# Will this change to a Trainium2 kernel pass its check?

The kernel runs 3 model parts in a row (gemma1b, dsv2, olmo1) on the 8 cores of one Trainium2 chip. It is written with Tile and Bass and kept as a source tree under src/, which a build step joins into one file. The check builds it, runs it in the instruction-level simulator with the race detector on, and compares the outputs with a reference. The source before the change passes.

## The change

~~~diff
--- a/src/dsv2/inputs.py
+++ b/src/dsv2/inputs.py
@@ -22,13 +22,14 @@
     k.pool.wait(after)
     for name in ("d_gate", "d_up"):
         k.m["d_pad"] = k.pool.done(k.nc.gpsimd.memset(k.sb[name][:, 16 * FF : 16 * FF + PAD], 0.0))
-def load_down(k, after):
-    down, n = k.ins["dsv2_w_down"], HIDDEN[-1][1]
+def zero_down(k, after):
     k.pool.wait(after)
     for rows in (slice(32, 64), slice(64, 128)):
         k.pool.wait(k.pool.last)
-        zeros = k.m["d_down zeros"] = k.pool.done(k.nc.gpsimd.memset(k.sb["d_down"][rows, 5, :], 0.0))
+        k.m["d_down zeros"] = k.pool.done(k.nc.gpsimd.memset(k.sb["d_down"][rows, 5, :], 0.0))
+def load_down(k, after):
+    down, n = k.ins["dsv2_w_down"], HIDDEN[-1][1]
     for j in range(5):
         k.m.setdefault("d_down", []).append(k.stream.load(k.sb["d_down"][:, j : j + 1, :], tiles(down, j, j + 1), after))
-    k.m["d_down"].append(k.stream.load(k.sb["d_down"][0:n, 5, :], down[640:684, :], zeros))
+    k.m["d_down"].append(k.stream.load(k.sb["d_down"][0:n, 5, :], down[640:684, :], k.m["d_down zeros"]))
 
--- a/src/olmo1/project.py
+++ b/src/olmo1/project.py
@@ -8,6 +8,7 @@
     a = ts(dve, temp[:], k.c["ident"], k.g["cos"], ALU.mult)
     dve.wait(a)
     k.m["o_rot"] = stt(dve, sb.tiny("o_rot", [128, 128], BF)[:], k.c["swap128"], k.g["sin"], temp[:], ALU.mult, ALU.add)
+    k.pool.wait(k.pool.last)
     k.m["ones_f"] = k.pool.done(k.nc.gpsimd.memset(sb.tiny("ones_f", [128, 1], F32)[:], 1.0))
 def send(k):
     k.m["y1T"] = k.exchange.gather(k.sb["y1T"][:], k.sb["y1b"][:, :, 0:48], "R p m t -> S p R m t", after=[k.m["y1b", 0]])
--- a/src/schedule.py
+++ b/src/schedule.py
@@ -113,6 +113,7 @@
         fold.fold_tile(k, "wq", n + 3)
     late(0), late(1)
     fold.fold_lift(k)
+    d_inputs.zero_down(k, k.m["folded"])
     late(2)
     finish.start(k, 0, 7)
     late(3)
@@ -148,10 +149,12 @@
         for k0 in (4, 8, 12):
             d_inputs.load_up(k, "gate", k0, k0 + 4, k.m["yr", 0])
         return
-    for k0 in (0, 4, 8, 12):
-        d_inputs.load_up(k, "up", k0, k0 + 4, k.m["kvT", 1])
-    d_inputs.load_down(k, k.m["folded"])
-    k.m["kT free"] = k.m["up done", 2]
+    if part == 1:
+        for k0 in (0, 4, 8, 12):
+            d_inputs.load_up(k, "up", k0, k0 + 4, k.m["kvT", 1])
+        k.m["kT free"] = k.m["up done", 2]
+        return
+    d_inputs.load_down(k, k.m["xg", 0])
 def dsv2_attention(k):
     project.latents(k, 0, 4)
     project.rotate_keys(k, 0, 3)
@@ -189,6 +192,7 @@
     d_out.send(k, 0, 2)
     turn_keys(k, (0, 1), 1, 2, 3)
     d_out.w_o(k, 1, 5)
+    stream_for_mlp(k, 2)
     for chunk in (3, 4, 5):
         o_inputs.load_keys(k, chunk, k.m["d_out", 1] if chunk == 3 else k.m["keys read", chunk - 4])
     d_out.residual(k, 1, 5)
@@ -209,10 +213,9 @@
         for n in quads:
             d_mlp.down(k, g, n // 2, n % 2, banks[n], n % 2 == 1)
     d_out.token_scales(k, 0, 5)
-    up(0, 0), up(0, 1), up(0, 2)
-    d_out.token_scales(k, 1, 4)
     act_tables.use(k, "silu")
-    up(0, 3), up(0, 4), up(0, 5)
+    for j in range(6):
+        up(0, j)
     d_mlp.act(k, 0)
     up(1, 0)
     down(0, 0, 1, 2, 3, banks=(4, 5, 6, 7))
@@ -233,6 +236,7 @@
     up(1, 5)
     d_mlp.act(k, 1)
     act_tables.use(k, "exp")
+    d_out.token_scales(k, 1, 4)
     up(2, 0)
     o_project.center(k, 4)
     down(1, 0, 1)
~~~

## Review

The diff splits load_down in src/dsv2/inputs.py into zero_down and load_down and moves the calls inside src/schedule.py. This look reads src/schedule.py around the first two hunks: what stands before and after the new zero_down call, and what does stream_for_mlp hold?

~~~text
$ cat -n src/schedule.py | sed -n '84,163p'
84	        out.residual(k, g, (1, 6, 7)[g], 0)
85	    act_tables.use(k, "gelu")
86	def stream_for_dsv2(k):
87	    done = [k.m["x1", 2], k.m["y_attn"]]
88	    inputs.load_down(k, 0, 3, k.m["hT", 0])
89	    inputs.load_down(k, 3, 7)
90	    d_inputs.load_tiles(k, "w_q", 4, 16)
91	    d_inputs.load_tiles(k, "w_lift", 0, 4)
92	    d_inputs.load_tiles(k, "w_o", 0, 16)
93	    d_inputs.pad(k, done)
94	    d_inputs.load_up(k, "gate", 0, 4, done)
95	UP = ((0, 2), (1, 3))
96	def gemma1b_down(k, g, banks=(0, 1, 2)):
97	    for c in range(3):
98	        mlp.down_part(k, g, c, banks[c], c == 1)
99	def gemma1b_mlp(k):
100	    up = lambda g, j: mlp.up_tile(k, g, j, UP[j % 2])
101	    late = lambda j: mlp.late_tile(k, 2, j, UP[j % 2])
102	    for j in range(7):
103	        up(0, j)
104	        for i in {1: (0, 1), 2: (2, 3), 3: (4, 5), 4: (6, 7), 5: (8,)}.get(j, ()):
105	            fold.fold_tile(k, "wkv", i)
106	    for j in range(7):
107	        up(1, j)
108	        if j > 3:
109	            fold.fold_tile(k, "wq", j - 4)
110	    act_tables.use(k, "exp")
111	    for n, bank in enumerate((4, 5, 6, 7, 4, 5)):
112	        mlp.down_part(k, n // 3, n % 3, bank, n % 3 == 1)
113	        fold.fold_tile(k, "wq", n + 3)
114	    late(0), late(1)
115	    fold.fold_lift(k)
116	    late(2)
117	    finish.start(k, 0, 7)
118	    late(3)
119	    finish.end(k, 0, 4)
120	    late(4)
121	    finish.send(k, 0, 5)
122	    finish.start(k, 1, 6)
123	    late(5)
124	    finish.end(k, 1, 7)
125	    late(6)
126	    finish.send(k, 1, 4)
127	    act_tables.use(k, "gelu")
128	    mlp.late_act(k, 2)
129	    act_tables.use(k, "exp")
130	def queries(k, g, banks):
131	    for part, bank in zip((2, 0, 1), banks):
132	        project.query_tile(k, g, part, bank)
133	    project.rotate_queries(k, g, banks[0])
134	def lift_half(k, g, banks):
135	    a, b, c, d = banks
136	    lift.latent_squares(k, g)
137	    lift.keys(k, g, 0, a)
138	    lift.keys(k, g, 1, b)
139	    lift.latent_scales(k, g, c)
140	    lift.values(k, g, d)
141	    lift.scale_keys(k, g, 0, a)
142	    lift.scale_keys(k, g, 1, b)
143	def turn_keys(k, banks, *halves):
144	    for n in halves:
145	        o_keys.turn_half(k, n // 2, n % 2, banks[n % 2], n % 2 == 1)
146	def stream_for_mlp(k, part):
147	    if part == 0:
148	        for k0 in (4, 8, 12):
149	            d_inputs.load_up(k, "gate", k0, k0 + 4, k.m["yr", 0])
150	        return
151	    for k0 in (0, 4, 8, 12):
152	        d_inputs.load_up(k, "up", k0, k0 + 4, k.m["kvT", 1])
153	    d_inputs.load_down(k, k.m["folded"])
154	    k.m["kT free"] = k.m["up done", 2]
155	def dsv2_attention(k):
156	    project.latents(k, 0, 4)
157	    project.rotate_keys(k, 0, 3)
158	    queries(k, 0, (5, 6, 7))
159	    gemma1b_down(k, 2)
160	    finish.rows(k, 0, (3, 4))
161	    project.latents(k, 1, 4)
162	    project.rotate_keys(k, 1, 3)
163	    queries(k, 1, (5, 6, 7))
~~~

Lines 114 to 126 put fold.fold_lift before late(2), so zero_down moves to line 116, ahead of finish.start; lines 151 to 154 hold the old load_down call behind the loads of "up". Following the remaining hunks of the diff: in what order do w_o, stream_for_mlp, residual, token_scales and load_keys run from line 164 on?

~~~text
$ cat -n src/schedule.py | sed -n '164,243p'
164	    stream_for_mlp(k, 1)
165	    lift_half(k, 0, (4, 5, 2, 3))
166	    d_attend.scores(k, 0, 0, 6)
167	    d_attend.scores(k, 0, 1, 7)
168	    d_attend.softmax(k, 0, (6, 7))
169	    warm(k, 6, 0)
170	    d_attend.turn_probs(k, 0, 0, 2)
171	    d_attend.turn_probs(k, 0, 1, 3)
172	    d_attend.mix(k, 0, 0, 6)
173	    d_attend.mix(k, 0, 1, 7)
174	    lift_half(k, 1, (4, 5, 0, 1))
175	    for chunk, free in ((0, k.m["query", 1, 1]), (1, k.m["query", 1, 1]), (2, [k.m["kn", 1, 1], k.m["d_v", 1]])):
176	        o_inputs.load_keys(k, chunk, free)
177	    d_attend.scores(k, 1, 0, 4)
178	    d_attend.scores(k, 1, 1, 5)
179	    d_attend.softmax(k, 1, (4, 5))
180	    finish.start(k, 2, 0)
181	    finish.end(k, 2, 1)
182	    d_attend.turn_probs(k, 1, 0, 2)
183	    d_attend.turn_probs(k, 1, 1, 3)
184	    d_attend.mix(k, 1, 0, 6)
185	    d_attend.mix(k, 1, 1, 7)
186	    d_out.w_o(k, 0, 4)
187	    d_out.residual(k, 0, 4)
188	    turn_keys(k, (0, 1), 0)
189	    d_out.send(k, 0, 2)
190	    turn_keys(k, (0, 1), 1, 2, 3)
191	    d_out.w_o(k, 1, 5)
192	    for chunk in (3, 4, 5):
193	        o_inputs.load_keys(k, chunk, k.m["d_out", 1] if chunk == 3 else k.m["keys read", chunk - 4])
194	    d_out.residual(k, 1, 5)
195	    turn_keys(k, (6, 7), 4)
196	    d_out.send(k, 1, 2)
197	    turn_keys(k, (6, 7), 5)
198	    finish.rows(k, 1, (2, 3))
199	    o_project.prepare(k)
200	    d_mlp.zero_rows(k)
201	def stream_for_olmo1(k):
202	    for i in range(3):
203	        for k0 in (0, 8):
204	            o_inputs.load_projection(k, i, k0, k0 + 8, ())
205	    o_inputs.load_values(k, 2, k.m["keys read", 2])
206	def dsv2_mlp_and_olmo1(k):
207	    up = lambda g, j: d_mlp.up_tile(k, g, j, UP[j % 2])
208	    def down(g, *quads, banks=(0, 1, 2, 3)):
209	        for n in quads:
210	            d_mlp.down(k, g, n // 2, n % 2, banks[n], n % 2 == 1)
211	    d_out.token_scales(k, 0, 5)
212	    up(0, 0), up(0, 1), up(0, 2)
213	    d_out.token_scales(k, 1, 4)
214	    act_tables.use(k, "silu")
215	    up(0, 3), up(0, 4), up(0, 5)
216	    d_mlp.act(k, 0)
217	    up(1, 0)
218	    down(0, 0, 1, 2, 3, banks=(4, 5, 6, 7))
219	    turn_keys(k, (4, 5), 6, 7)
220	    o_inputs.load_values(k, 3, k.m["keys read", 3])
221	    up(1, 1)
222	    turn_keys(k, (4, 5), 8, 9)
223	    up(1, 2)
224	    d_mlp.finish(k, 0, 6)
225	    o_project.send(k)
226	    finish.rows(k, 2, (4, 5))
227	    up(1, 3)
228	    turn_keys(k, (6, 7), 10, 11)
229	    for part in (0, 1):
230	        o_inputs.load_values(k, part, k.m["keys read", part + 4])
231	    o_inputs.load_wo(k, k.m["y1b", 0])
232	    up(1, 4)
233	    up(1, 5)
234	    d_mlp.act(k, 1)
235	    act_tables.use(k, "exp")
236	    up(2, 0)
237	    o_project.center(k, 4)
238	    down(1, 0, 1)
239	    for i in range(3):
240	        o_project.project(k, i, 5)
241	    o_project.token_scales(k, 4)
242	    down(1, 2, 3)
243	    o_inputs.load_values(k, 4, k.m["y0_rows", 2].read)
~~~

The diff puts zero_down at line 116, the new load_down after w_o(k, 1, 5) at line 191, and token_scales(k, 1, 4) moving from line 213 to behind line 235, after d_mlp.act(k, 1). From these names: which lines of src/ place, write or read d_down, xg and the results of token_scales?

~~~text
$ grep -rnE 'd_down|"xg"|token_scales|"folded"|d_scale|zero_rows|mlp_scale|y_rms' src
src/olmo1/project.py:28:def token_scales(k, bank):
src/gemma1b/inputs.py:26:def load_down(k, k0, k1, after=()):
src/gemma1b/turn_x.py:31:def token_scales(k):
src/schedule.py:43:    turn_x.token_scales(k)
src/schedule.py:88:    inputs.load_down(k, 0, 3, k.m["hT", 0])
src/schedule.py:89:    inputs.load_down(k, 3, 7)
src/schedule.py:153:    d_inputs.load_down(k, k.m["folded"])
src/schedule.py:200:    d_mlp.zero_rows(k)
src/schedule.py:211:    d_out.token_scales(k, 0, 5)
src/schedule.py:213:    d_out.token_scales(k, 1, 4)
src/schedule.py:241:    o_project.token_scales(k, 4)
src/dsv2/inputs.py:25:def load_down(k, after):
src/dsv2/inputs.py:30:        zeros = k.m["d_down zeros"] = k.pool.done(k.nc.gpsimd.memset(k.sb["d_down"][rows, 5, :], 0.0))
src/dsv2/inputs.py:32:        k.m.setdefault("d_down", []).append(k.stream.load(k.sb["d_down"][:, j : j + 1, :], tiles(down, j, j + 1), after))
src/dsv2/inputs.py:33:    k.m["d_down"].append(k.stream.load(k.sb["d_down"][0:n, 5, :], down[640:684, :], zeros))
src/dsv2/mlp.py:6:    k.pe.wait(k.m["d_pad"], k.m[w], k.m["xg", h], k.banks.free[bank])
src/dsv2/mlp.py:11:def zero_rows(k):
src/dsv2/mlp.py:35:    k.pe.wait(k.m["d_down"], k.m["d_hid", g], k.banks.free[bank])
src/dsv2/mlp.py:39:            t = mm(k, y[:, s, :], sb["d_down"][:, j, 128 * m : 128 * m + 128], sb[f"d_hid{g}"][:, j, :], j == 0, j == 5, mark=j == 5)
src/dsv2/plan.py:6:        ("d_down", [128, 6, 2048], BF))
src/dsv2/fold.py:13:    dve.wait(k.m.get(f"d_{what}_raw"), k.m.get(("loaded", f"d_{what}_raw")), k.m["gains"], k.m.get("folded"))
src/dsv2/fold.py:22:    k.m["folded"] = k.m[f"d_{what}"] = a
src/dsv2/fold.py:42:    k.m["folded"] = t
src/dsv2/out.py:35:    k.m["xg", g] = k.exchange.gather(sb[f"xg{g}"].bitcast(I32)[:], sb["xg_src"].bitcast(I32)[:, g, :], "R p c -> S p R c", after=[a, k.m["xg_src", g], *before])
src/dsv2/out.py:36:def token_scales(k, g, bank):
src/dsv2/out.py:39:    k.dve.wait(k.m["xg", g])
~~~

The grep shows xg set at src/dsv2/out.py:35 and awaited at src/dsv2/mlp.py:6 and src/dsv2/out.py:39, and folded set at src/dsv2/fold.py:22 and 42. Following xg and token_scales into src/dsv2/out.py: is xg, 0 set before the new load_down, and what does token_scales write, in which bank, for whom?

~~~text
$ cat -n src/dsv2/out.py | sed -n '1,60p'
1	import concourse.bass as bass
2	from src.common.kit import ALU, F32, I32, X
3	from src.common.norms import over_tokens, squares
4	from src.common.ops import copy, mm, rsqrt, tt
5	from src.dsv2.config import YT
6	def _cols(g):
7	    return slice(128 * g, 128 * g + 128)
8	def w_o(k, g, bank):
9	    sb = k.sb
10	    k.pe.wait(k.m["d_mix", g], k.m["loaded", "d_wo"], k.banks.free[bank])
11	    for m in (0, 1):
12	        for j in range(16):
13	            k.m["d_out", g] = mm(k, k.banks.acc(bank, 128, 128, 128 * m), sb["d_wo"][:, j, 128 * m : 128 * m + 128],
14	                                 sb[f"d_mix{g}"][:, j // 2, j % 2, :], j == 0, j == 15, mark=j == 15)
15	def residual(k, g, bank):
16	    sb, dve = k.sb, k.dve
17	    shape = lambda a: a.rearrange("p (r o t) -> p r o t", r=8, o=1)
18	    dve.wait(k.m["d_out", g], k.m["gains"])
19	    for m in (0, 1):
20	        x = sb[f"yr{g}"][:, :, bass.ds((k.dve_pid * 2 + m) % YT, 1), :]
21	        a = tt(dve, shape(sb["x2"][:, m, _cols(g)]), shape(k.banks.acc(bank, 128, 128, 128 * m)), x, ALU.add)
22	    k.banks.free[bank] = k.m["x2", g] = a
23	    dve.wait(a)
24	    e = tt(dve, sb["xg_src"][:, g, 0:256].rearrange("p (m t) -> p m t", m=2), sb["x2"][:, :, _cols(g)], over_tokens(k.g["d_m"], 128), ALU.mult)
25	    k.m["xg_src", g] = e
26	    k.m["x2_sq", g] = squares(k, sb["x2"][:, :, _cols(g)], a, sb["x2_sq"][:, :, _cols(g)])
27	def send(k, g, bank):
28	    sb = k.sb
29	    k.pe.wait(k.m["x2_sq", g], k.m["ones"], k.banks.free[bank])
30	    for m in (0, 1):
31	        t = mm(k, k.banks.acc(bank, 128, 1), sb["x2_sq"][:, m, _cols(g)], sb["ones"][:, 0:1], m == 0, m == 1, mark=m == 1)
32	    k.dve.wait(t)
33	    a = k.banks.free[bank] = copy(k.dve, sb["xg_src"].bitcast(F32)[:, g, 128:129], k.banks.acc(bank, 128, 1))
34	    before = [k.m["y0b", 2]] if g else []
35	    k.m["xg", g] = k.exchange.gather(sb[f"xg{g}"].bitcast(I32)[:], sb["xg_src"].bitcast(I32)[:, g, :], "R p c -> S p R c", after=[a, k.m["xg_src", g], *before])
36	def token_scales(k, g, bank):
37	    sb = k.sb
38	    total, scale = sb.tiny(f"x2_total{g}", [128, 1], F32), sb.tiny(f"x2_scale{g}", [128, 1], F32)
39	    k.dve.wait(k.m["xg", g])
40	    parts = sb[f"xg{g}"].bitcast(F32)[:, :, 128:129].rearrange("p r c -> p c r")
41	    a = k.dve.done(k.nc.vector.tensor_reduce(out=total[:], in_=parts, axis=X, op=ALU.add))
42	    k.act.wait(a, k.m["eps"])
43	    a = rsqrt(k, scale[:], scale[:], total[:], 1.0 / 2048, sb["eps"][:])
44	    k.pe.wait(a, k.m["ident_f"], k.banks.free[bank])
45	    t = mm(k, k.banks.acc(bank, 128, 128), scale[:].to_broadcast([128, 128]), sb["ident_f"][:], True, True, mark=True)
46	    k.dve.wait(t)
47	    k.m["r2", g] = k.banks.free[bank] = copy(k.dve, sb["r2"][:, _cols(g)], k.banks.acc(bank, 128, 128))
~~~

The same grep shows src/dsv2/mlp.py:6 awaiting xg, line 35 awaiting d_down, and zero_rows at line 11. Following them: do up_tile, act, zero_rows or finish read what token_scales produces, and does any of them wait on a value that token_scales(k, 1, 4) sets before its new place?

~~~text
$ cat -n src/dsv2/mlp.py | sed -n '1,60p'
1	from src.common.kit import ACT, ALU
2	from src.common.ops import act_copy, activate, copy, mm, tt
3	from src.dsv2.config import FF, GROUPS, HIDDEN, half
4	def _product(k, g, j, w, bank):
5	    (_, n), (h, c0), h0 = GROUPS[g], half(g), HIDDEN[j][0]
6	    k.pe.wait(k.m["d_pad"], k.m[w], k.m["xg", h], k.banks.free[bank])
7	    for kt in range(16):
8	        t = mm(k, k.banks.acc(bank, 128, n), k.sb[w][:, FF * kt + h0 : FF * kt + h0 + 128], k.sb[f"xg{h}"][:, kt // 2, 128 * (kt % 2) + c0 : 128 * (kt % 2) + c0 + n],
9	               kt == 0, kt == 15, mark=kt == 15)
10	    return t
11	def zero_rows(k):
12	    for g in range(3):
13	        for rows in (slice(32, 64), slice(64, 128)):
14	            k.pool.wait(k.pool.last)
15	            k.m["d_zeros"] = k.pool.done(k.nc.gpsimd.memset(k.sb[f"d_hid{g}"][rows, 5, :], 0.0))
16	def up_tile(k, g, j, banks):
17	    sb, (c0, n), size = k.sb, GROUPS[g], HIDDEN[j][1]
18	    for w, bank, out in (("d_gate", banks[0], sb["d_a"]), ("d_up", banks[1], sb[f"d_hid{g}"])):
19	        t = _product(k, g, j, w, bank)
20	        k.dve.wait(t, k.m["r2", half(g)[0]], k.m.get("d_a free"), k.m["d_zeros"])
21	        k.m["d_ab", g] = k.banks.free[bank] = tt(k.dve, out[0:size, j, 0:n], k.banks.acc(bank, size, n), sb["r2"][0:size, c0 : c0 + n], ALU.mult)
22	def act(k, g):
23	    sb, n, size = k.sb, GROUPS[g][1], HIDDEN[-1][1]
24	    parts = ((slice(0, 128), slice(0, 5)), (slice(0, size), slice(5, 6)))
25	    k.act.wait(k.m["d_ab", g])
26	    for rows, tiles in parts:
27	        s = activate(k, sb["d_a"][rows, tiles, 0:n], sb["d_a"][rows, tiles, 0:n], ACT.Silu)
28	    k.dve.wait(s)
29	    for rows, tiles in parts:
30	        hid = sb[f"d_hid{g}"][rows, tiles, :]
31	        k.m["d_hid", g] = k.m["d_a free"] = tt(k.dve, hid, sb["d_a"][rows, tiles, 0:n], hid, ALU.mult)
32	def down(k, g, i, quad, bank, on_act):
33	    sb, n, src = k.sb, GROUPS[g][1], k.sb[f"d_y_src{g}"]
34	    y = k.banks.acc(bank, 128, 4 * n).rearrange("p (s t) -> p s t", s=4)
35	    k.pe.wait(k.m["d_down"], k.m["d_hid", g], k.banks.free[bank])
36	    for s in range(4):
37	        m = 2 * (4 * quad + s) + i
38	        for j in range(6):
39	            t = mm(k, y[:, s, :], sb["d_down"][:, j, 128 * m : 128 * m + 128], sb[f"d_hid{g}"][:, j, :], j == 0, j == 5, mark=j == 5)
40	    lane = k.act if on_act else k.dve
41	    lane.wait(t)
42	    out = src[:, 4 * quad : 4 * quad + 4, i, :]
43	    e = k.banks.free[bank] = act_copy(k, out, y) if on_act else copy(k.dve, out, y)
44	    k.m["d_y part", g, i, quad] = e
45	    if i and quad:
46	        parts = [k.m["d_y part", g, a, b] for a in (0, 1) for b in (0, 1)]
47	        k.m["d_y", g] = k.exchange.scatter(sb[f"d_y_dst{g}"][:], src[:], "R p S i t -> S p R i t", after=parts)
48	def finish(k, g, bank):
49	    sb, (c0, n) = k.sb, GROUPS[g]
50	    y = k.banks.acc(bank, 128, 2 * n)
51	    k.pe.wait(k.m["d_y", g], k.banks.free[bank])
52	    for r in range(8):
53	        t = mm(k, y, k.c["ident"], sb[f"d_y_dst{g}"][:, r, :, :], r == 0, r == 7, mark=r == 7)
54	    k.dve.wait(t)
55	    cols, y = slice(c0, c0 + n), y.rearrange("p (i t) -> p i t", i=2)
56	    k.m["y1b", g] = k.banks.free[bank] = tt(k.dve, sb["y1b"][:, :, cols], y, sb["x2"][:, :, cols], ALU.add)
~~~

Of r2, src/dsv2/mlp.py:20 waits for half(g)[0] alone, and line 21 reads r2 at columns c0 to c0 + n of GROUPS[g]; src/dsv2/out.py:47 writes r2 by halves of 128 columns. Both names come from src/dsv2/config.py: does group 1 lie in half 0, so that up(1, j) needs no second token_scales?

~~~text
$ cat -n src/dsv2/config.py | sed -n '1,40p'
1	TOKENS, D, FF = 256, 2048, 684
2	YT = 9
3	SCALE = 0.093819419
4	HIDDEN = [(128 * j, min(128, FF - 128 * j)) for j in range(6)]
5	PAD = 128 * 6 - FF
6	GROUPS = ((0, 48), (48, 80), (128, 128))
7	def half(g):
8	    return divmod(GROUPS[g][0], 128)
~~~

The new zero_down writes d_down after folded, and src/dsv2/plan.py:6 in the grep declares d_down with shape 128 by 6 by 2048. Following d_down to its declaration: where are its bytes placed, and which other tensors of that plan lie near it?

~~~text
$ cat -n src/dsv2/plan.py | sed -n '1,60p'
1	from src.common.kit import BF, F32
2	from src.dsv2.config import FF, GROUPS, PAD
3	def place(k):
4	    row = k.sb.row
5	    row("C", 0, ("d_wq", [128, 9, 384], BF), ("d_wkv", [128, 9, 192], BF), ("d_lift", [128, 4, 512], BF), ("d_wo", [128, 16, 256], BF),
6	        ("d_down", [128, 6, 2048], BF))
7	    row("C", 27264, ("d_wq_raw", [128, 16, 384], BF), ("d_wkv_raw", [128, 16, 192], BF))
8	    row("A", 0, ("d_gate", [128, 16 * FF + PAD], BF), ("d_up", [128, 16 * FF + PAD], BF))
9	    at = row("D", 43712, *((f"yr{h}", [128, 8, 11, 16], BF) for h in (0, 1)),
10	             *((f"kvT{h}", [128, 512], BF) for h in (0, 1)), *((f"kv_src{h}", [128, 64], BF) for h in (0, 1)),
11	             *((f"k_raw{h}", [128, 128], BF) for h in (0, 1)))
12	    at = row("D", at, ("qn", [128, 2, 256], BF), ("q_raw", [128, 256], BF), ("q_rot", [128, 256], BF), ("d_t1", [128, 128], F32),
13	        ("d_t2", [128, 128], F32), ("d_cosT", [128, 256], BF), ("d_sinT", [128, 256], BF), ("d_mix_src", [128, 2, 128], BF),
14	        ("k_rot", [128, 256], BF), ("kn", [128, 2, 256], BF), ("fold", [128, 384], F32))
15	    assert k.sb.at["fold"] == 58304 and at <= 60096
16	    row("D", 60096, ("x2", [128, 2, 256], F32))
17	    row("D", 0, ("lat_sq0", [128, 4, 128], BF), ("lat_r0", [128, 128], F32), ("d_prob0", [128, 2, 128], F32), ("d_probn0", [128, 2, 128], BF),
18	        ("d_probT0", [128, 2, 128], BF), ("d_v", [128, 2, 256], BF), ("d_mix0", [128, 8, 2, 128], BF))
19	    row("D", 8704, ("lat_sq1", [128, 4, 128], BF), ("lat_r1", [128, 128], F32), ("d_probn1", [128, 2, 256], BF), ("d_probT1", [128, 2, 256], BF))
20	    row("D", 13312, ("d_mix1", [128, 8, 2, 128], BF))
21	    row("D", 17408, ("xg1", [128, 8, 258], BF), ("d_prob1", [128, 2, 256], F32))
22	    row("D", 27136, ("xg0", [128, 8, 258], BF), ("xg_src", [128, 2, 258], BF))
23	    row("D", 12288, ("x2_sq", [128, 2, 256], BF))
24	    row("D", 0, ("r2", [128, 256], F32), ("d_a", [128, 6, 128], BF))
25	    row("D", 3584, ("y1_tok", [128, 2, 256], BF), *((f"d_hid{g}", [128, 6, n], BF) for g, (_, n) in enumerate(GROUPS)), ("y1b", [128, 2, 256], BF))
26	    row("D", 8704, *((f"d_y_src{g}", [128, 8, 2, n], BF) for g, (_, n) in enumerate(GROUPS)))
27	    for g, place_ in enumerate((58560, 43712, 32768)):
28	        row("D", place_, (f"d_y_dst{g}", [128, 8, 2, GROUPS[g][1]], BF))
29	    row("B", 24576, ("y1_all0", [128, 8, 256], BF), ("y1_all1", [128, 8, 256], BF))
~~~

GROUPS 0 and 1 end by column 128, so up(1, j) needs only r2 of half 0. plan.py:5-7 puts d_down tile 5 at C 43136 to 47232 (22656 + 5 x 4096), over d_wkv_raw, which ends at 45696. Following row C and the Pool engine: what else lies there, and which lines use k.pool?

~~~text
$ grep -rnE 'row\("C"|gpsimd|pool\.|^class |def (load|gather|scatter|wait|done|last|tiny)\(' src
src/olmo1/project.py:11:    k.m["ones_f"] = k.pool.done(k.nc.gpsimd.memset(sb.tiny("ones_f", [128, 1], F32)[:], 1.0))
src/olmo1/plan.py:6:    row("C", 0, ("o_keys", [128, 4, 16, 128], BF))
src/olmo1/plan.py:7:    at = row("C", 0, ("o_v0", [128, 64, 128], BF), ("y1T", [128, 8, 2, 48], BF), ("o_c", [128, 16, 48], BF), ("o_sq", [128, 16, 48], BF),
src/gemma1b/inputs.py:34:        k.m["pad"] = k.pool.done(k.nc.gpsimd.memset(k.sb[name][:, KT * FF : KT * FF + PAD], 0.0))
src/gemma1b/plan.py:9:    row("C", 22656, ("junk", [128, 3, 1152], BF), ("x48", [48, 1152], BF))
src/gemma1b/qkv.py:45:    pool.wait(a, k.m.get(("kr free", slot)))
src/schedule.py:280:    k.pool.wait(k.exchange.all_read)
src/common/finished.py:1:class Finished:
src/common/finished.py:13:    def done(self):
src/common/kit.py:14:class Kit:
src/common/kit.py:21:        self.pool = Lane(tc, nc.gpsimd, "pool")
src/common/arena.py:5:class Arena:
src/common/arena.py:20:    def tiny(self, name, shape, dtype):
src/common/banks.py:2:class Banks:
src/common/stream.py:4:class Stream:
src/common/stream.py:8:    def load(self, out, in_, after=()):
src/common/lanes.py:1:class Mark:
src/common/lanes.py:4:class Lane:
src/common/lanes.py:9:    def done(self, inst):
src/common/lanes.py:14:    def wait(self, *marks):
src/common/consts.py:24:class Batch:
src/common/consts.py:27:    def load(self, out, in_):
src/common/consts.py:42:        k.m[name] = k.pool.done(nc.gpsimd.memset(sb.tiny(name, [128, 128], BF)[:], value))
src/common/consts.py:43:    k.m["eps"] = k.pool.done(nc.gpsimd.memset(sb.tiny("eps", [128, 1], F32)[:], 1e-6))
src/common/exchange.py:4:class Exchange:
src/common/exchange.py:10:        pool.wait(after)
src/common/exchange.py:13:        trigger = pool.eng.remote_dma_broadcast_einops(out, in_, remote_sem=arrived, local_sem=read, **word)
src/common/exchange.py:15:        mark.read = Mark(read, pool.eng.remote_dma_broadcast_local_sem_inc)
src/common/exchange.py:22:            self.k.m["prime_src"] = self.k.pool.done(self.k.nc.gpsimd.memset(sb.tiny("prime_src", [128, 2], F32)[:], 0.0))
src/common/exchange.py:25:    def gather(self, out, in_, word, after=()):
src/common/exchange.py:27:    def scatter(self, out, in_, word, after=()):
src/dsv2/inputs.py:22:    k.pool.wait(after)
src/dsv2/inputs.py:24:        k.m["d_pad"] = k.pool.done(k.nc.gpsimd.memset(k.sb[name][:, 16 * FF : 16 * FF + PAD], 0.0))
src/dsv2/inputs.py:27:    k.pool.wait(after)
src/dsv2/inputs.py:29:        k.pool.wait(k.pool.last)
src/dsv2/inputs.py:30:        zeros = k.m["d_down zeros"] = k.pool.done(k.nc.gpsimd.memset(k.sb["d_down"][rows, 5, :], 0.0))
src/dsv2/mlp.py:14:            k.pool.wait(k.pool.last)
src/dsv2/mlp.py:15:            k.m["d_zeros"] = k.pool.done(k.nc.gpsimd.memset(k.sb[f"d_hid{g}"][rows, 5, :], 0.0))
src/dsv2/plan.py:5:    row("C", 0, ("d_wq", [128, 9, 384], BF), ("d_wkv", [128, 9, 192], BF), ("d_lift", [128, 4, 512], BF), ("d_wo", [128, 16, 256], BF),
src/dsv2/plan.py:7:    row("C", 27264, ("d_wq_raw", [128, 16, 384], BF), ("d_wkv_raw", [128, 16, 192], BF))
(43 lines in all)
~~~

Row C lines printed show junk from 22656 (3 x 1152 x 2 bytes) and x48 (1152 x 2 bytes), ending at 31872, below tile 5; three of 43 lines stay unprinted. Following k.pool.last of the diff to src/common/lanes.py: what do done, wait and last do?

~~~text
$ cat -n src/common/lanes.py | sed -n '1,50p'
1	class Mark:
2	    def __init__(self, sem, value):
3	        self.sem, self.value = sem, value
4	class Lane:
5	    def __init__(self, tc, eng, name):
6	        self.eng, self.name = eng, name
7	        self.sem = tc.alloc_semaphore(f"lane_{name}")
8	        self.count, self.seen = 0, {}
9	    def done(self, inst):
10	        inst.then_inc(self.sem, 1)
11	        self.count += 1
12	        self.last = Mark(self.sem, self.count)
13	        return self.last
14	    def wait(self, *marks):
15	        want = {}
16	        for m in flat(marks):
17	            if m.value > max(want.get(id(m.sem), (0,))[0], self.seen.get(id(m.sem), 0)):
18	                want[id(m.sem)] = (m.value, m.sem)
19	        for key, (value, sem) in want.items():
20	            self.eng.wait_ge(sem, value)
21	            self.seen[key] = value
22	def flat(marks):
23	    for m in marks:
24	        if m is None:
25	            continue
26	        if isinstance(m, (list, tuple)):
27	            yield from flat(m)
28	        else:
29	            yield m
~~~

The new load_down waits on xg, 0, which src/dsv2/out.py:35 takes from k.exchange.gather, while exchange.py:10 to 15 in the grep trigger transfers from the Pool engine. Following gather there: which semaphore does the mark stand for, and can later transfers reach the count that the stream waits on?

~~~text
$ cat -n src/common/exchange.py | sed -n '1,50p'
1	from concourse import mybir
2	from src.common.lanes import Mark
3	F32 = mybir.dt.float32
4	class Exchange:
5	    def __init__(self, k):
6	        self.k, self.sends = k, 0
7	        self.all_read = []
8	    def _send(self, after, out, in_, **word):
9	        pool = self.k.pool
10	        pool.wait(after)
11	        n, self.sends = self.sends, self.sends + 1
12	        arrived, read = self.k.tc.alloc_semaphore(f"arrived{n}"), self.k.tc.alloc_semaphore(f"read{n}")
13	        trigger = pool.eng.remote_dma_broadcast_einops(out, in_, remote_sem=arrived, local_sem=read, **word)
14	        mark = Mark(arrived, trigger.ins.remote_sem_inc())
15	        mark.read = Mark(read, pool.eng.remote_dma_broadcast_local_sem_inc)
16	        mark.ready = after
17	        self.all_read.append(mark.read)
18	        return mark
19	    def prime(self):
20	        sb = self.k.sb
21	        if "prime_src" not in sb.tensors:
22	            self.k.m["prime_src"] = self.k.pool.done(self.k.nc.gpsimd.memset(sb.tiny("prime_src", [128, 2], F32)[:], 0.0))
23	        landing = sb.tiny(f"prime{self.sends}", [128, 8, 2], F32)
24	        self.all_read.append(self.gather(landing[:], sb["prime_src"][:], "R p c -> S p R c", after=[self.k.m["prime_src"]]))
25	    def gather(self, out, in_, word, after=()):
26	        return self._send(after, out, in_, repeat=word)
27	    def scatter(self, out, in_, word, after=()):
28	        return self._send(after, out, in_, rearrange=word)
~~~

The diff moves five loads and one last load of d_down on k.stream to behind w_o(k, 1, 5), with a new wait. The grep names Stream.load in src/common/stream.py:8. On which queue and semaphore do these loads run, how are earlier and later loads ordered, and can a wait there hold others back?

~~~text
$ cat -n src/common/stream.py | sed -n '1,50p'
1	from src.common.lanes import Mark
2	def tiles(dram, k0, k1, p=128):
3	    return dram[p * k0 : p * k1, :].rearrange("(k p) c -> p k c", p=p)
4	class Stream:
5	    def __init__(self, k, depth=16):
6	        self.k, self.depth, self.count = k, depth, 0
7	        self.ring = [k.tc.alloc_semaphore(f"stream{i}") for i in range(depth)]
8	    def load(self, out, in_, after=()):
9	        sp = self.k.sp
10	        sp.wait(after)
11	        turn, slot = divmod(self.count, self.depth)
12	        self.count += 1
13	        if turn:
14	            sp.wait(Mark(self.ring[slot], 16 * turn))
15	        sp.eng.dma_start(out=out, in_=in_).then_inc(self.ring[slot], 16)
16	        return Mark(self.ring[slot], 16 * (turn + 1))
~~~

Exchange gives each transfer its own semaphores, and ring marks in stream.py follow issue order. Open: the scatter of d_y 0 into d_y_dst0 (D 58560) followed the DVE wait on xg 1 and no longer does, while the one on xg 0 still precedes it; also, what folded covers. Which other tensors lie in row D near 58560, and which engine sets folded?

~~~text
$ grep -rnE 'row\("D"|^ {8,16}.*\], (BF|F32)\)(, \(|\)$|,$)|what.*_raw|"folded"\] =' src
src/olmo1/plan.py:8:             ("o_mix", [128, 8, 2, 48], BF))
src/olmo1/plan.py:10:    row("D", 36864, ("o_v1", [128, 16, 128], BF))
src/olmo1/plan.py:11:    at = row("D", 46272, ("o_v2", [128, 16, 128], BF), ("o_wo", [128, 16, 256], BF))
src/olmo1/plan.py:13:    at = row("D", 40960, ("o_e", [96, 128], F32), ("o_p", [96, 128], BF), ("o_pT", [128, 96], BF), ("o_qk", [128, 4, 48], BF),
src/olmo1/plan.py:14:             ("o_vT", [128, 96], F32), ("o_q", [128, 96], BF), ("o_qxk", [128, 96], F32))
src/olmo1/plan.py:16:    row("D", 25600, ("o_cg", [128, 16, 48], BF))
src/olmo1/plan.py:17:    row("D", 31232, ("o_s", [128, 96], F32))
src/gemma1b/plan.py:7:        ("w_q", [128, 9, 256], BF), ("w_o", [128, 8, 1152], BF))
src/gemma1b/plan.py:10:    at = row("D", 0, ("mask", [128, 2, 384], BF), ("cos", [128, 3, 128], BF), ("sin", [128, 3, 128], BF), ("head_gains", [1, 512], BF),
src/gemma1b/plan.py:11:             ("ck", [128, 3, 256], F32), ("sk", [128, 3, 256], F32), ("cq", [128, 2, 256], F32), ("sq", [128, 2, 256], F32),
src/gemma1b/plan.py:12:             ("kT", [128, 2, 384], BF), ("qT", [128, 2, 192], BF), ("v", [128, 3, 256], BF), ("t1", [128, 2, 256], F32),
src/gemma1b/plan.py:13:             ("t2", [128, 2, 256], F32), ("kr", [128, 2, 256], BF), ("prob", [128, 2, 384], F32), ("probn", [128, 2, 384], BF),
src/gemma1b/plan.py:14:             ("probT", [128, 3, 192], BF))
src/gemma1b/plan.py:15:    at = row("D", at, ("mix_src", [128, 8, 2, 24], BF), ("mix", [128, 8, 2, 24], BF), ("cos_q", [128, 2, 128], BF), ("sin_q", [128, 2, 128], BF))
src/gemma1b/plan.py:17:    at = row("D", 32768, ("xo", [128, KT, OWN], BF), ("x1", [128, KT, OWN], F32))
src/gemma1b/plan.py:19:        at = row("D", at, (f"nsq{slot}", [128, KT, EACH], BF), (f"yg{slot}", [128, KT, EACH], F32), (f"x1g{slot}", [128, KT, EACH], F32))
src/gemma1b/plan.py:21:        at = row("D", at, (f"h_src{g}", [128, KT, EACH], BF), (f"yr_src{g}", [128, KT + 2, EACH], BF))
src/gemma1b/plan.py:22:    at = row("D", at, ("y0_tok", [16, 1152], BF))
src/gemma1b/plan.py:25:        row("D", BLOCK * g, (f"hT{g}", [128, 8, KT, EACH], BF), (f"hid{g}", [128, 7, 128], BF), (f"y_src{g}", [128, 8, KT, EACH], BF),
src/gemma1b/plan.py:26:            (f"y_dst{g}", [128, 8, KT, EACH], BF))
src/gemma1b/plan.py:27:    row("D", BLOCK * 2 + 2304 + 1792, ("gate2", [128, 7, 128], BF))
src/gemma1b/plan.py:28:    row("D", BLOCK * GROUPS, ("act1", [128, 2, 128], BF))
src/dsv2/plan.py:6:        ("d_down", [128, 6, 2048], BF))
src/dsv2/plan.py:9:    at = row("D", 43712, *((f"yr{h}", [128, 8, 11, 16], BF) for h in (0, 1)),
src/dsv2/plan.py:12:    at = row("D", at, ("qn", [128, 2, 256], BF), ("q_raw", [128, 256], BF), ("q_rot", [128, 256], BF), ("d_t1", [128, 128], F32),
src/dsv2/plan.py:13:        ("d_t2", [128, 128], F32), ("d_cosT", [128, 256], BF), ("d_sinT", [128, 256], BF), ("d_mix_src", [128, 2, 128], BF),
src/dsv2/plan.py:14:        ("k_rot", [128, 256], BF), ("kn", [128, 2, 256], BF), ("fold", [128, 384], F32))
src/dsv2/plan.py:16:    row("D", 60096, ("x2", [128, 2, 256], F32))
src/dsv2/plan.py:17:    row("D", 0, ("lat_sq0", [128, 4, 128], BF), ("lat_r0", [128, 128], F32), ("d_prob0", [128, 2, 128], F32), ("d_probn0", [128, 2, 128], BF),
src/dsv2/plan.py:18:        ("d_probT0", [128, 2, 128], BF), ("d_v", [128, 2, 256], BF), ("d_mix0", [128, 8, 2, 128], BF))
src/dsv2/plan.py:19:    row("D", 8704, ("lat_sq1", [128, 4, 128], BF), ("lat_r1", [128, 128], F32), ("d_probn1", [128, 2, 256], BF), ("d_probT1", [128, 2, 256], BF))
src/dsv2/plan.py:20:    row("D", 13312, ("d_mix1", [128, 8, 2, 128], BF))
src/dsv2/plan.py:21:    row("D", 17408, ("xg1", [128, 8, 258], BF), ("d_prob1", [128, 2, 256], F32))
src/dsv2/plan.py:22:    row("D", 27136, ("xg0", [128, 8, 258], BF), ("xg_src", [128, 2, 258], BF))
src/dsv2/plan.py:23:    row("D", 12288, ("x2_sq", [128, 2, 256], BF))
src/dsv2/plan.py:24:    row("D", 0, ("r2", [128, 256], F32), ("d_a", [128, 6, 128], BF))
src/dsv2/plan.py:25:    row("D", 3584, ("y1_tok", [128, 2, 256], BF), *((f"d_hid{g}", [128, 6, n], BF) for g, (_, n) in enumerate(GROUPS)), ("y1b", [128, 2, 256], BF))
src/dsv2/plan.py:26:    row("D", 8704, *((f"d_y_src{g}", [128, 8, 2, n], BF) for g, (_, n) in enumerate(GROUPS)))
src/dsv2/plan.py:28:        row("D", place_, (f"d_y_dst{g}", [128, 8, 2, GROUPS[g][1]], BF))
src/dsv2/fold.py:11:    dest, raw, n = sb[f"d_{what}"], sb[f"d_{what}_raw"], {"wkv": 192, "wq": 384}[what]
(43 lines in all)
~~~

The rows show o_v2 and o_wo ending at 58560 (46272 + 4096 + 8192) where d_y_dst0 begins, so of the printed late rows fold lies under it. They did not show which engine sets folded at fold.py:42; that stays open. Question for the check: does the earlier memset or the later xg 1 wait leave any access unordered?

## Verdict

1. Changed: the d_down memsets move to schedule.py:116, its loads move behind w_o(k, 1, 5) with a wait on xg 0, and token_scales(k, 1, 4) moves behind act(k, 1).
2. Memset: tile 5 (C 43136 to 47232) overlaps d_wkv_raw (plan.py:5-7). The wait on folded is the old one, but the Pool comes earlier. fold.py:42 was not read in context, so this is open, likely safe. The last load still waits for the zeros.
3. Pool counts: lanes.py:9-13 counts on one semaphore; zero_down, prepare and zero_rows each wait on pool.last, so their memsets stay ordered. Three Pool grep lines stayed unprinted.
4. Stream: xg 0 is set at line 189, before its use; exchange.py:12 gives each transfer its own semaphores; stream.py:11-16 counts the ring in issue order. No cycle appears.
5. r2: GROUPS 0 and 1 lie in half 0 (config.py:6-8), so up(1, j) needs no second half; up(2, 0) follows the moved call. Exp is chosen again before it, and out.py:44 waits for bank 4.
6. Weightiest: the scatter of d_y 0 no longer follows the DVE wait on xg 1. Its landing place, D 58560 to 60096, overlaps fold, likely finished before xg 0. A later y1T gather waits for d_y 0, which each core triggers on its Pool behind xg 1, after w_o(k, 1, 5). It comes out ordered.

Forecast: passes.

## The check

~~~text
tile_stack_gemma1b_dsv2_olmo1.py: 42 modules, 1591 lines
Relative error of output 0 in the simulator: 4.993e-03
Relative error of output 1 in the simulator: 6.618e-03
Relative error of output 2 in the simulator: 7.546e-03
1 passed
~~~

## What the pass rests on

The changed kernel passes; the check did not show which order made it safe. The open point was fold.py:42 and the engine behind folded, which the early memset waits on over d_wkv_raw. This look reads src/dsv2/fold.py: which engine reads the raw tiles?

~~~text
$ cat -n src/dsv2/fold.py | sed -n '1,45p'
1	from src.common.kit import ALU, BF, F32
2	from src.common.ops import copy, stt, ts, turn
3	def _pairs(out, src, temp):
4	    if out.shape[1] == 192:
5	        return [(out, src, temp)]
6	    by_head = lambda a: a.rearrange("p (h c) -> p h c", h=2)
7	    return [(by_head(out[:, 0:256]), by_head(src)[:, :, 0:128], by_head(temp)[:, :, 0:128]),
8	            (by_head(out[:, 256:384]), by_head(src)[:, :, 128:192], by_head(temp)[:, :, 128:192])]
9	def fold_tile(k, what, j):
10	    sb, dve, g = k.sb, k.dve, k.g["d_a"]
11	    dest, raw, n = sb[f"d_{what}"], sb[f"d_{what}_raw"], {"wkv": 192, "wq": 384}[what]
12	    temp = sb["fold"][:, 0:n]
13	    dve.wait(k.m.get(f"d_{what}_raw"), k.m.get(("loaded", f"d_{what}_raw")), k.m["gains"], k.m.get("folded"))
14	    if j < 7:
15	        a = ts(dve, temp, raw[:, j + 9, :], g[:, j + 9 : j + 10], ALU.mult)
16	        dve.wait(a)
17	    for out, src, t in _pairs(dest[:, j, :], raw[:, j, :], temp):
18	        if j < 7:
19	            a = stt(dve, out, src, g[:, j : j + 1], t, ALU.mult, ALU.add)
20	        else:
21	            a = ts(dve, out, src, g[:, j : j + 1], ALU.mult)
22	    k.m["folded"] = k.m[f"d_{what}"] = a
23	def fold_lift(k):
24	    k.dve.wait(k.m["loaded", "d_lift"], k.m["gains"])
25	    for j in range(4):
26	        k.m["d_lift"] = ts(k.dve, k.sb["d_lift"][:, j, :], k.sb["d_lift"][:, j, :], k.g["d_c"][:, j : j + 1], ALU.mult)
27	def turn_tables(k, bank):
28	    wide = k.sb["fold"][:].bitcast(BF)[:, 0:512].rearrange("p (a b c d) -> p a b c d", a=2, b=2, c=4)
29	    k.pool.wait(k.m["dsv2_small"])
30	    for at, name in enumerate(("cos", "sin")):
31	        for i in (0, 1):
32	            a = copy(k.pool, wide[:, at, i], k.sb[f"d_{name}"][:, i, :].unsqueeze(1).to_broadcast([128, 4, 32]))
33	    k.pe.wait(a, k.banks.free[bank])
34	    for at in (0, 1):
35	        for i in (0, 1):
36	            src = wide[:, at, i].rearrange("p a b -> p (a b)")
37	            t = turn(k, k.banks.turn(bank, 128, 128, 256 * at + 128 * i), src, k.c["ident"], mark=i == 1)
38	    k.act.wait(t)
39	    from_psum = lambda name, at: k.act.done(k.nc.scalar.copy(k.sb[name][:], k.banks.turn(bank, 128, 256, at)))
40	    from_psum("d_cosT", 0)
41	    k.m["d_tables"] = k.banks.free[bank] = from_psum("d_sinT", 256)
42	    k.m["folded"] = t
~~~

The other candidate is the wait on k.pool.last that the change adds before the memset of ones_f in src/olmo1/project.py. It matters where a waiter on the zeros mark could be satisfied by the ones_f increment. This grep goes to lib/concourse: where is SemaphoreRace raised or described?

~~~text
$ grep -rnE 'SemaphoreRace|semaphore race|RaceCondition' lib/concourse
(library or docs, not printed)
~~~

The second candidate may turn on whether increments by one engine count as ordered when its instructions are issued in program order. This grep goes to docs for the words on that: which page and lines say how completions and semaphore increments of one engine are ordered?

~~~text
$ grep -rnE '[Rr]ace|in.order|out of order|same engine|pipelin' docs
(library or docs, not printed)
~~~

fold.py shows DVE reads of d_wkv_raw and turn_tables copies on the Pool; the lib grep pointed to race_detector.pyi:41-54 and 141, and the docs grep showed nothing decisive on engine order. This look reads the detector's stub: when does a wait that a later Pool increment could also meet count as a race?

~~~text
$ cat -n lib/concourse/race_detector.pyi | sed -n '56,135p'
(library or docs, not printed)
~~~

The load of d_down tile 5 waits on the zeros mark at the SP queue, and ones_f in src/olmo1/project.py is the next memset on the Pool among printed lines. This grep follows the Pool lane over src/: where do ones_f, prepare and the Pool copies stand, and which lines use the Pool in dsv2?

~~~text
$ grep -rnE 'k\.pool|turn_tables|prepare\(|"ones_f"|down zeros|zero_down|def turn_half|"o_keys"' src
src/olmo1/inputs.py:5:    k.m["keys", chunk] = k.stream.load(k.sb["o_keys"][:, chunk % PLACES], k.ins["olmo1_k_past"][b : b + CHUNK, h, :, :].rearrange("b s e -> s b e"), after)
src/olmo1/project.py:4:def prepare(k):
src/olmo1/project.py:11:    k.pool.wait(k.pool.last)
src/olmo1/project.py:12:    k.m["ones_f"] = k.pool.done(k.nc.gpsimd.memset(sb.tiny("ones_f", [128, 1], F32)[:], 1.0))
src/olmo1/plan.py:6:    row("C", 0, ("o_keys", [128, 4, 16, 128], BF))
src/olmo1/attend.py:12:    k.pe.wait(k.m["o_qxk"], k.m["ones_f"], k.banks.free[new_bank])
src/olmo1/attend.py:13:    k.m["o_new"] = mm(k, k.banks.acc(new_bank, PAIRS, 1), sb["o_qxk"][:], sb["ones_f"][:], True, True, mark=True)
src/olmo1/keys.py:3:def turn_half(k, chunk, part, bank, on_act):
src/olmo1/keys.py:7:        t = turn(k, k.banks.turn(bank, 128, 128, 128 * i), sb["o_keys"][:, chunk % PLACES, 8 * part + i, :], k.c["ident"], mark=i == 7)
src/gemma1b/inputs.py:34:        k.m["pad"] = k.pool.done(k.nc.gpsimd.memset(k.sb[name][:, KT * FF : KT * FF + PAD], 0.0))
src/gemma1b/qkv.py:30:    sb, dve, pool, n = k.sb, k.dve, k.pool, _rows(what, i)
src/schedule.py:77:    fold.turn_tables(k, 7)
src/schedule.py:116:    d_inputs.zero_down(k, k.m["folded"])
src/schedule.py:203:    o_project.prepare(k)
src/schedule.py:282:    k.finished.output(k.pool, "y2_all", k.m["y2_rows"])
src/schedule.py:283:    k.finished.output(k.pool, "y1_all1", k.m["y1_rows", 1])
src/schedule.py:284:    k.pool.wait(k.exchange.all_read)
src/common/finished.py:4:        self.lanes = (k.pe, k.act, k.dve, k.pool, k.sp)
src/common/consts.py:42:        k.m[name] = k.pool.done(nc.gpsimd.memset(sb.tiny(name, [128, 128], BF)[:], value))
src/common/consts.py:43:    k.m["eps"] = k.pool.done(nc.gpsimd.memset(sb.tiny("eps", [128, 1], F32)[:], 1e-6))
src/common/consts.py:50:    batch, at = Batch(k, k.pool, "consts2"), 0
src/common/exchange.py:9:        pool = self.k.pool
src/common/exchange.py:22:            self.k.m["prime_src"] = self.k.pool.done(self.k.nc.gpsimd.memset(sb.tiny("prime_src", [128, 2], F32)[:], 0.0))
src/dsv2/inputs.py:7:    batch = Batch(k, k.pool, "dsv2_small")
src/dsv2/inputs.py:22:    k.pool.wait(after)
src/dsv2/inputs.py:24:        k.m["d_pad"] = k.pool.done(k.nc.gpsimd.memset(k.sb[name][:, 16 * FF : 16 * FF + PAD], 0.0))
src/dsv2/inputs.py:25:def zero_down(k, after):
src/dsv2/inputs.py:26:    k.pool.wait(after)
src/dsv2/inputs.py:28:        k.pool.wait(k.pool.last)
src/dsv2/inputs.py:29:        k.m["d_down zeros"] = k.pool.done(k.nc.gpsimd.memset(k.sb["d_down"][rows, 5, :], 0.0))
src/dsv2/inputs.py:34:    k.m["d_down"].append(k.stream.load(k.sb["d_down"][0:n, 5, :], down[640:684, :], k.m["d_down zeros"]))
src/dsv2/mlp.py:14:            k.pool.wait(k.pool.last)
src/dsv2/mlp.py:15:            k.m["d_zeros"] = k.pool.done(k.nc.gpsimd.memset(k.sb[f"d_hid{g}"][rows, 5, :], 0.0))
src/dsv2/fold.py:27:def turn_tables(k, bank):
src/dsv2/fold.py:29:    k.pool.wait(k.m["dsv2_small"])
src/dsv2/fold.py:32:            a = copy(k.pool, wide[:, at, i], k.sb[f"d_{name}"][:, i, :].unsqueeze(1).to_broadcast([128, 4, 32]))
~~~

The stub lines did not state the rule for a wait that a later increment can meet. The grep shows prepare at schedule.py:203, and the Pool memset of ones_f at project.py:12 directly behind the added wait. This patch removes that wait alone: does the increment of ones_f then race with the SP wait on the zeros mark?

The wait at src/olmo1/project.py:11 orders the ones_f increment of the Pool lane after the second d_down memset. The last d_down load makes the SP queue wait for that memset's count, and the change issues this load late, behind w_o(k, 1, 5). Before the change that SP wait preceded load_keys of chunks 0 to 2, so the key turns and the second send likely put it ahead of ones_f. Now no read line does so. Without the wait, the ones_f increment can likely stand in for the memset's, which should be a semaphore race.

~~~diff
--- a/src/olmo1/project.py
+++ b/src/olmo1/project.py
@@ -8,7 +8,6 @@
     a = ts(dve, temp[:], k.c["ident"], k.g["cos"], ALU.mult)
     dve.wait(a)
     k.m["o_rot"] = stt(dve, sb.tiny("o_rot", [128, 128], BF)[:], k.c["swap128"], k.g["sin"], temp[:], ALU.mult, ALU.add)
-    k.pool.wait(k.pool.last)
     k.m["ones_f"] = k.pool.done(k.nc.gpsimd.memset(sb.tiny("ones_f", [128, 1], F32)[:], 1.0))
 def send(k):
     k.m["y1T"] = k.exchange.gather(k.sb["y1T"][:], k.sb["y1b"][:, :, 0:48], "R p m t -> S p R m t", after=[k.m["y1b", 0]])
~~~

The run likely stops with SemaphoreRace on the lane_pool semaphore, between the ones_f memset increment and the SP queue's wait for the d_down zeros. The build should still accept the kernel.

~~~text
tile_stack_gemma1b_dsv2_olmo1.py: 42 modules, 1590 lines
E   concourse.bass_interp.WorkerRaceCondition: Worker process crashed during simulation: 1 (exit code 1), 2 (exit code 1), 3 (exit code 1), 4 (exit code 1), 5 (exit code 1), 6 (exit code 1), 7 (exit code 1), 8 (exit code 1)
E   Worker 1 raised bass_rust.RaceCondition: Serialization hazard (Pool instruction with Q7 core 0 writing SBUF partitions 64-79 then Pool instruction with Q7 core 4 writing SBUF partitions 64-79): the earlier instruction is Pool instruction #44 and engine Pool is only synchronized with Pool instructions through #43 when the current instruction issues; two Q7 cores both reading, or both writing, the same 16 SBUF partitions at the same time can corrupt data and hang the Pool engine (seen on trn2 hardware). Make the Pool engine wait for the earlier instruction's completion before it issues the current one.
E   Earlier instruction:
E   I-1614 :  PL Memset wait:S[lane_pool]>=25 out=[dt.bfloat16@timed_kernel/d_down_159_set+796672:[[12288, 64], [1, 2048]]] mode=Const constant=0  update:S[lane_pool]++1 layer=timed_kernel
E   Current instruction:
E   I-2551 :  PL Memset out=[dt.float32@timed_kernel/ones_f_2550_set:[[1, 128], [1, 1]]] mode=Const constant=1065353216  update:S[lane_pool]++1 layer=timed_kernel
E   (The other workers' errors are in this exception's `raised`, and on stderr.)
1 failed
~~~

## Why

The wait on k.pool.last at src/olmo1/project.py:11 holds the Pool's ones_f memset until the second d_down memset (tile 5, partitions 64 to 127) has completed. With it the changed kernel passed; with that line alone removed, worker 1 raised RaceCondition, a serialization hazard: both memsets write partitions 64-79, and the Pool was synchronized only through instruction #43, while the d_down memset is #44. The runs do not isolate which moved call made the wait matter.

The try slipped in its cause: it forecast a SemaphoreRace between the ones_f increment and the SP wait on the zeros, but the message concerns two Pool writes.

In these runs the ones_f memset failed where the Pool was not synchronized with the earlier d_down memset and held with the explicit wait, while the source before the change passed without that line.

Read before the verdict: src/schedule.py:84-163, src/schedule.py:164-243, src/dsv2/out.py:1-60, src/dsv2/mlp.py:1-60, src/dsv2/config.py:1-40, src/dsv2/plan.py:1-60, src/common/lanes.py:1-50, src/common/exchange.py:1-50, src/common/stream.py:1-50.
